# Will this change to a Trainium2 kernel pass its check?

The kernel runs 3 model parts in a row (qwen306, citri, f5) on the 8 cores of one Trainium2 chip. It is written with Tile and Bass and kept as a source tree under src/, which a build step joins into one file. The check builds it, runs it in the instruction-level simulator with the race detector on, and compares the outputs with a reference. The source before the change passes.

## The change

~~~diff
--- a/src/citri/config.py
+++ b/src/citri/config.py
@@ -7,6 +7,6 @@
 B_AT = (74, 72)
 POSITIONS = 640
 EPS = 1e-6
-WARM = {"halo": 7, "gelu": 8, "pool": (5, 8), "gate": (5, 6)}
+WARM = {"halo": 7, "gelu": 8, "pool": (2, 4), "gate": (5, 6)}
 EDGE = 52
 
--- a/src/common/attend.py
+++ b/src/common/attend.py
@@ -1,18 +1,16 @@
-from src.common import warm
 from src.common.mm import turn_blocks
 from src.common.softmax import divide, exp_rows
 class Attention:
-    def __init__(self, k, s, keys, tensors, scores, collect, room, ahead, dve_brings, free, spare, idle):
+    def __init__(self, k, s, keys, tensors, scores, collect, room, ahead, dve_brings, free, spare):
         self.k, self.s, self.keys, self.t = k, s, keys, tensors
         self.prob, self.probT, self.v = (tensors["prob0"], tensors["prob1"]), tensors["probT"], tensors["V"]
-        self.emit, self.take, self.room, self.ahead, self.dve_brings, self.free, self.spare, self.idle = scores, collect, room, ahead, dve_brings, free, spare, idle
+        self.emit, self.take, self.room, self.ahead, self.dve_brings, self.free, self.spare = scores, collect, room, ahead, dve_brings, free, spare
         self.score, self.exp, self.turned, self.back, self.mixed, self.scaled, self.out, self.acc, self.chunks = ({} for _ in range(9))
     def p(self, u):
         return self.prob[u // 2 % 2][:, u % 2, 0 : 128 * self.keys[u // 2]]
     def scores(self, u):
         self.acc[u], ready = self.room(u)
         self.s.pe.need(*ready)
-        warm.ahead(self.k, self.idle(u), self.acc[u])
         self.score[u] = self.s.pe(self.emit(u, self.acc[u]))
     def softmax(self, u):
         acc = self.acc[u][:, 0 : 128 * self.keys[u // 2]]
@@ -82,7 +80,6 @@
         self.collect(last)
         ends(self.turned[last], *self.prob)
         ends(self.exp[2 * last + 1], self.t["peak"])
-        ends(self.score[2 * last + 1], self.k.arena.warm)
         ends(self.mixed[last], self.probT, self.v)
         ends(self.scaled[last], self.t["rinv"])
         ends(self.out[last], self.t["mix"], self.k.consts.ident, *self.k.arena.psum)
--- a/src/common/warm.py
+++ b/src/common/warm.py
@@ -1,9 +1,7 @@
 def warm(k, s, n, bank):
     if n:
-        s.ends_at(s.pe(ahead(k, n, k.arena.bank(bank))), k.arena.warm, k.arena.psum[bank // 2])
-def ahead(k, n, acc):
-    cols, m = k.arena.warm[:], None
-    for _ in range(n):
-        m = k.nc.tensor.matmul(acc[:, 0:512], cols[:, 0:128], cols, start=True, stop=True)
-    return m
+        cols = k.arena.warm[:]
+        for _ in range(n):
+            m = k.nc.tensor.matmul(k.arena.bank(bank), cols[:, 0:128], cols, start=True, stop=True)
+        s.ends_at(s.pe(m), k.arena.warm, k.arena.psum[bank // 2])
 
--- a/src/f5/attention.py
+++ b/src/f5/attention.py
@@ -2,7 +2,7 @@
 from src.common.mm import blocks, chain, cols, turn_blocks
 from src.common.norm import spread_rstd
 from src.common.order import Section
-from src.common.warm import ahead, warm
+from src.common.warm import warm
 from src.f5.setup import scale_weights
 from src.f5.config import EPS, KT, QT, SCALE, WARM, source
 ALU, ACT = mybir.AluOpType, mybir.ActivationFunctionType
@@ -82,7 +82,6 @@
         for h in range(2):
             rows, bank = slice(64 * h, 64 * h + 64), self.k.arena.bank(h)
             s.pe.need(self.peak.get((i - 1, h)))
-            ahead(self.k, WARM["step"], bank)
             self.score[i, h] = s.pe(nc.tensor.matmul(bank, f["qkT"][rows, 0, 128 * i : 128 * i + 128], f["qkT"][rows, 1, :], start=True, stop=True))
         for h in range(2):
             s.dve.need(self.score[i, h])
@@ -145,9 +144,11 @@
     def run(self):
         k, s, f = self.k, self.s, self.f
         self.scores(0)
+        warm(k, s, WARM["fill"], 6)
         self.turn(0)
         self.scores(1)
         ready = self.bring()
+        warm(k, s, WARM["fill"], 6)
         for i in range(QT):
             self.columns(i)
             if i + 1 < QT:
@@ -163,7 +164,7 @@
         self.values(last, ready)
         self.collect(last - 1)
         self.collect(last)
-        s.ends_at(self.less[last], f["qkT"], f["row"], k.consts.ones, k.arena.warm)
+        s.ends_at(self.less[last], f["qkT"], f["row"], k.consts.ones)
         s.ends_at(self.turned[last], f["peak"])
         s.ends_at(self.mixed[last], f["V"], f["probT"])
         s.ends_at(self.scaled[last], f["rinv"])
--- a/src/f5/config.py
+++ b/src/f5/config.py
@@ -5,7 +5,7 @@
 EPS = 1e-6
 SCALE = 0.125
 PARTS, WIDE = 4, 256
-WARM = {"square": 4, "power": 4, "norm": 6, "gather": 8, "step": 1, "turn": 3, "mix": 16}
+WARM = {"square": 4, "power": 4, "norm": 6, "gather": 8, "turn": 3, "fill": 3, "mix": 16}
 SHIFT_A, SCALE_A, GATE_A, SHIFT_M, SCALE_M, GATE_M = range(6)
 def source(i):
     return i % 6
--- a/src/qwen306/attention.py
+++ b/src/qwen306/attention.py
@@ -3,7 +3,6 @@
 from src.qwen306.config import A_TILES, B_TILES
 from src.qwen306.qkv import STEPS, Qkv
 ORDER = (0, 1, 2, 7, 3, 6, 5, 4)
-IDLE = 2
 EARLY = 3
 BESIDE = {9: 2, 10: 2, 11: 2}
 def place_of(q, i):
@@ -37,7 +36,7 @@
         with Section(k, "qwen_attention") as s:
             self.s, self.x = s, Qkv(k, s)
             x = self.x
-            self.a = a = Attention(k, s, [i + 1 for i in ORDER], q, self.scores, self.collect, self.room, lambda u: u < 2 * EARLY or 7 in x.ev_r, lambda t: t in (3, 5), lambda kt: (x.ev_q[kt], x.ones), lambda: (a.exp[2 * EARLY - 1],), lambda u: IDLE if u > 3 else 0)
+            self.a = a = Attention(k, s, [i + 1 for i in ORDER], q, self.scores, self.collect, self.room, lambda u: u < 2 * EARLY or 7 in x.ev_r, lambda t: t in (3, 5), lambda kt: (x.ev_q[kt], x.ones), lambda: (a.exp[2 * EARLY - 1],))
             units = a.run()
             for t in range(STEPS):
                 for _ in range(BESIDE.get(t, 0)):
~~~

## Review

The change drops warm-up matmuls from the attention of src/common/attend.py and src/f5/attention.py, adds two fills on bank 6 and lowers the pool counts in src/citri/config.py. In the Columns class, who writes or reads bank 6 between scores(0) and the loop?

~~~text
$ cat -n src/f5/attention.py | sed -n '75,154p'
75	class Columns:
76	    def __init__(self, k, s):
77	        self.k, self.s, self.f = k, s, k.f
78	        self.score, self.peak, self.turned, self.row, self.less, self.exp, self.mixed, self.scaled, self.back, self.out = ({} for _ in range(10))
79	        self.even = lambda i: 2 + 2 * (i % 2)
80	    def scores(self, i):
81	        nc, f, s = self.k.nc, self.f, self.s
82	        for h in range(2):
83	            rows, bank = slice(64 * h, 64 * h + 64), self.k.arena.bank(h)
84	            s.pe.need(self.peak.get((i - 1, h)))
85	            ahead(self.k, WARM["step"], bank)
86	            self.score[i, h] = s.pe(nc.tensor.matmul(bank, f["qkT"][rows, 0, 128 * i : 128 * i + 128], f["qkT"][rows, 1, :], start=True, stop=True))
87	        for h in range(2):
88	            s.dve.need(self.score[i, h])
89	            u = 2 * i + h
90	            self.peak[i, h] = s.dve(nc.vector.tensor_reduce(out=f["peak"][:, u : u + 1], in_=self.k.arena.bank(h), axis=mybir.AxisListType.X, op=ALU.max, negate=True))
91	    def turn(self, i, free=None):
92	        nc, f, s, bank = self.k.nc, self.f, self.s, self.k.arena.bank(self.even(i))[:, 0:128]
93	        if i < 2:
94	            zero = self.k.arena.warm[:, 0:128]
95	            s.pe.need(free)
96	            s.ends_at(s.pe(nc.tensor.matmul(bank, zero, zero, start=True, stop=True)), self.k.arena.warm)
97	        s.pe.need(self.peak[i, 0], self.peak[i, 1], self.exp.get(i - 2))
98	        for h in range(2):
99	            m = nc.tensor.matmul(bank[64 * h : 64 * h + 1, :], f["peak"][:, 2 * i + h : 2 * i + h + 1], self.k.consts.ident[:], start=True, stop=True)
100	        self.turned[i] = s.pe(m)
101	        s.act.need(self.turned[i], self.less.get(i - 2))
102	        self.row[i] = s.act(nc.scalar.activation(f["row"][0:65, i % 2, :], bank[0:65, :], ACT.Copy, scale=1024.0))
103	    def columns(self, i):
104	        nc, f, s = self.k.nc, self.f, self.s
105	        s.pe.need(self.row[i])
106	        rows, banks = [slice(64 * h, 64 * h + 64) for h in range(2)], [self.k.arena.bank(self.even(i) + h) for h in range(2)]
107	        for h in range(2):
108	            one = slice(64 * h, 64 * h + 1)
109	            nc.tensor.matmul(banks[h], self.k.consts.ones[one, :], f["row"][one, i % 2, :].unsqueeze(1).to_broadcast([1, QT, 128]), start=True, stop=False)
110	        for kt in range(QT):
111	            for h in range(2):
112	                m = nc.tensor.matmul(cols(banks[h], kt), f["qkT"][rows[h], 1, 128 * kt : 128 * kt + 128], f["qkT"][rows[h], 0, 128 * i : 128 * i + 128], start=False, stop=kt == QT - 1)
113	                if kt == QT - 1:
114	                    self.less[i] = s.pe(m)
115	    def exponent(self, i):
116	        s = self.s
117	        s.act.need(self.less[i], self.mixed.get(i - 2))
118	        self.exp[i] = s.act(self.k.nc.scalar.activation(self.f["probT"][:, i % 2, :], self.k.arena.psum[1 + i % 2][:, :], ACT.Exp))
119	    def values(self, i, ready):
120	        nc, f, s = self.k.nc, self.f, self.s
121	        bank = self.k.arena.bank(6 + i % 2)[:, 0:130].rearrange("p (h n) -> p h n", h=2)
122	        s.pe.need(self.exp[i], ready, self.out.get(i - 2))
123	        for h in range(2):
124	            for kt in range(QT):
125	                m = nc.tensor.matmul(bank[:, h, :], cols(f["probT"][:, i % 2, 512 * h : 512 * h + 512], kt), f["V"][:, kt, h, 0:65], start=kt == 0, stop=kt == QT - 1)
126	        self.mixed[i] = s.pe(m)
127	        rinv = f["rinv"][:, 2 * i : 2 * i + 2]
128	        s.dve.need(self.mixed[i], self.back.get(i - 2))
129	        m = s.dve(nc.vector.reciprocal(out=rinv, in_=bank[:, :, 64]))
130	        s.dve.need(m)
131	        self.scaled[i] = s.dve(nc.vector.tensor_tensor(out=f["mix"][:, i % 2, :].rearrange("p (h n) -> p h n", h=2), in0=bank[:, :, 0:64], in1=rinv.unsqueeze(2).to_broadcast([128, 2, 64]), op=ALU.mult))
132	    def collect(self, i):
133	        nc, f, s = self.k.nc, self.f, self.s
134	        bank = self.k.arena.bank16(6 + i % 2)[:, 512:640]
135	        s.pe.need(self.scaled[i])
136	        self.back[i] = s.pe(turn_blocks(s, bank, [f["mix"][:, i % 2, :]]))
137	        s.act.need(self.back[i])
138	        self.out[i] = s.act(nc.scalar.copy(f["mS"][:, 2 * i : 2 * i + 2, :].rearrange("p s t -> p (s t)"), bank))
139	    def bring(self):
140	        nc, f, s, bank = self.k.nc, self.f, self.s, self.k.arena.bank16(5)
141	        s.act.need(s.pe(turn_blocks(s, bank, [cols(f["qb"][:, 2, :], i) for i in range(QT)])))
142	        v = s.act(nc.scalar.copy(f["V"][:, :, :, 0:64], bank[:, 0:512].rearrange("p (i h n) -> p i h n", i=QT, h=2)))
143	        s.ends_at(v, f["qb"])
144	        return v
145	    def run(self):
146	        k, s, f = self.k, self.s, self.f
147	        self.scores(0)
148	        self.turn(0)
149	        self.scores(1)
150	        ready = self.bring()
151	        for i in range(QT):
152	            self.columns(i)
153	            if i + 1 < QT:
154	                self.turn(i + 1, ready)
~~~

The order on bank 6 needs the rules of Section. What does ends_at record, does a later call replace an earlier one for the same tile, and how does need order engines?

~~~text
$ cat -n src/common/order.py | sed -n '1,80p'
1	from typing import NamedTuple
2	class Mark(NamedTuple):
3	    lane: object
4	    n: int
5	class Lane:
6	    def __init__(self, engine, sem):
7	        self.engine, self.sem, self.n, self.seen = engine, sem, 0, {}
8	    def __call__(self, inst):
9	        inst.then_inc(self.sem, 1)
10	        self.n += 1
11	        return Mark(self, self.n)
12	    def need(self, *marks):
13	        for m in marks:
14	            if m is not None and self.seen.get(m.lane, 0) < m.n:
15	                self.engine.wait_ge(m.lane.sem, m.n)
16	                self.seen[m.lane] = m.n
17	class Section:
18	    def __init__(self, kit, name):
19	        self.kit, self.name, nc = kit, name, kit.nc
20	        self.pe = Lane(nc.tensor, kit.sems["pe"])
21	        self.act = Lane(nc.scalar, kit.sems["act"])
22	        self.dve = Lane(nc.vector, kit.sems["dve"])
23	        self.pool = Lane(nc.gpsimd, kit.sems["pool"])
24	        self.sp = Lane(nc.sync, kit.sems["sp"])
25	        self.dmas, self.ends, self.done = {}, {}, {}
26	    def __enter__(self):
27	        self.guard = self.kit.tc.tile_critical(name=self.name, done=self.done)
28	        self.guard.__enter__()
29	        return self
30	    def dma(self, sem, out, in_, engine=None):
31	        lane = self.dmas.setdefault(id(sem), Lane(None, sem))
32	        (engine or self.kit.nc.sync).dma_start(out=out, in_=in_).then_inc(sem, 16)
33	        lane.n += 16
34	        return Mark(lane, lane.n)
35	    def ends_at(self, mark, *tensors):
36	        for t in tensors:
37	            self.ends[id(t)] = (t, mark)
38	    def __exit__(self, *exc):
39	        if exc[0] is None:
40	            for t, mark in self.ends.values():
41	                self.done.setdefault((mark.lane.sem, mark.n), []).append(t[:])
42	            for lane in (self.pe, self.act, self.dve, self.pool, self.sp, *self.dmas.values()):
43	                if lane.n:
44	                    self.done.setdefault((lane.sem, lane.n), [])
45	        return self.guard.__exit__(*exc)
~~~

Section.ends_at keeps one mark per tile, the latest. Before line 125 no writer of bank 6 shows on the lines read. In the rest of run, which marks end arena.warm, psum[3] and the other banks?

~~~text
$ cat -n src/f5/attention.py | sed -n '145,215p'
145	    def run(self):
146	        k, s, f = self.k, self.s, self.f
147	        self.scores(0)
148	        self.turn(0)
149	        self.scores(1)
150	        ready = self.bring()
151	        for i in range(QT):
152	            self.columns(i)
153	            if i + 1 < QT:
154	                self.turn(i + 1, ready)
155	            if i + 2 < QT:
156	                self.scores(i + 2)
157	            self.exponent(i)
158	            if i:
159	                self.values(i - 1, ready)
160	            if i > 1:
161	                self.collect(i - 2)
162	        last = QT - 1
163	        self.values(last, ready)
164	        self.collect(last - 1)
165	        self.collect(last)
166	        s.ends_at(self.less[last], f["qkT"], f["row"], k.consts.ones, k.arena.warm)
167	        s.ends_at(self.turned[last], f["peak"])
168	        s.ends_at(self.mixed[last], f["V"], f["probT"])
169	        s.ends_at(self.scaled[last], f["rinv"])
170	        s.ends_at(self.back[last], f["mix"], k.consts.ident)
171	        s.ends_at(self.peak[last, 1], k.arena.psum[0])
172	        s.ends_at(self.exp[last - 1], k.arena.psum[1])
173	        s.ends_at(self.exp[last], k.arena.psum[2])
174	        s.ends_at(self.out[last], k.arena.psum[3], f["mS"])
175	        return self.out[last]
176	def attention(k):
177	    with Section(k, "f5_attention") as s:
178	        done = Columns(k, s).run()
179	        s.sp.need(done)
180	        k.stream.pump(s, "fdown3")
~~~

The end marks of run are also needed against every other user of the warm tile. Where in src/ are warm, ahead, WARM and the idle argument used?

~~~text
$ grep -rnE 'warm|WARM|idle|IDLE|ahead' src
src/citri/mix.py:5:from src.common.warm import warm
src/citri/mix.py:6:from src.citri.config import A_AT, B_AT, C, COLS, CT, EPS, HT, TAPS, WARM
src/citri/mix.py:29:            warm(k, s, WARM["halo"], 4)
src/citri/mix.py:76:        warm(k, s, WARM["gelu"], 7)
src/citri/config.py:10:WARM = {"halo": 7, "gelu": 8, "pool": (5, 8), "gate": (5, 6)}
src/citri/gate.py:6:from src.common.warm import warm
src/citri/gate.py:8:from src.citri.config import COLS, CT, POSITIONS, WARM
src/citri/gate.py:28:        warm(k, s, WARM["pool"][b], 4)
src/citri/gate.py:41:        warm(k, s, WARM["gate"][b], 4)
src/qwen306/config.py:10:WARM = 6
src/qwen306/config.py:11:WARM_START = 8
src/qwen306/attention.py:6:IDLE = 2
src/qwen306/attention.py:40:            self.a = a = Attention(k, s, [i + 1 for i in ORDER], q, self.scores, self.collect, self.room, lambda u: u < 2 * EARLY or 7 in x.ev_r, lambda t: t in (3, 5), lambda kt: (x.ev_q[kt], x.ones), lambda: (a.exp[2 * EARLY - 1],), lambda u: IDLE if u > 3 else 0)
src/qwen306/qkv.py:3:from src.common.warm import warm
src/qwen306/qkv.py:4:from src.qwen306.config import D, EPS, HEAD, KT, SCALE, TILES, WARM_START
src/qwen306/qkv.py:52:            warm(self.k, s, WARM_START, 5)
src/qwen306/oproj.py:5:from src.common.warm import warm
src/qwen306/oproj.py:6:from src.qwen306.config import KT, OT, WARM
src/qwen306/oproj.py:42:            warm(k, s, WARM, 7)
src/common/norm.py:2:from src.common.warm import warm
src/common/norm.py:9:def rstd_diagonal(k, s, squares, ready, n, back, eps, bank, rs, diag, idle=0, spare=None):
src/common/norm.py:18:    warm(k, s, idle, spare)
src/common/norm.py:34:def spread_rstd(k, s, squares, ready, n, back, eps, bank, rs, diag, idle=0, spare=None):
src/common/norm.py:35:    _, m = rstd_diagonal(k, s, squares, ready, n, back, eps, bank, rs, diag, idle, spare)
src/common/warm.py:1:def warm(k, s, n, bank):
src/common/warm.py:3:        s.ends_at(s.pe(ahead(k, n, k.arena.bank(bank))), k.arena.warm, k.arena.psum[bank // 2])
src/common/warm.py:4:def ahead(k, n, acc):
src/common/warm.py:5:    cols, m = k.arena.warm[:], None
src/common/arena.py:14:        self.warm = self.at("warm", [P, 512], BF16, KEEP + 4480)
src/common/consts.py:21:        fills = (self.ident, 0.0), (self.mask, 0.0), (self.ones, 2.0**-10), (self.eps6, 1e-6), (self.minus_half, -0.5), (self.ones32, 1.0), (self.kit.arena.warm, 0.0), (self.rows[2], 0.0)
src/common/attend.py:1:from src.common import warm
src/common/attend.py:5:    def __init__(self, k, s, keys, tensors, scores, collect, room, ahead, dve_brings, free, spare, idle):
src/common/attend.py:8:        self.emit, self.take, self.room, self.ahead, self.dve_brings, self.free, self.spare, self.idle = scores, collect, room, ahead, dve_brings, free, spare, idle
src/common/attend.py:15:        warm.ahead(self.k, self.idle(u), self.acc[u])
src/common/attend.py:68:                if v < 2 * n and v not in self.acc and (v == u or self.ahead(v)):
src/common/attend.py:85:        ends(self.score[2 * last + 1], self.k.arena.warm)
src/f5/config.py:8:WARM = {"square": 4, "power": 4, "norm": 6, "gather": 8, "step": 1, "turn": 3, "mix": 16}
src/f5/mlp.py:5:from src.common.warm import warm
src/f5/mlp.py:6:from src.f5.config import EPS, GATE_A, GATE_M, HT, KT, PARTS, SHIFT_M, WARM, WIDE
src/f5/mlp.py:26:    warm(k, s, WARM["mix"], 5)
(52 lines in all)
~~~

The same change edits the Attention class. What do its waits look like before the edit?

~~~text
$ cat -n src/common/attend.py | sed -n '1,80p'
1	from src.common import warm
2	from src.common.mm import turn_blocks
3	from src.common.softmax import divide, exp_rows
4	class Attention:
5	    def __init__(self, k, s, keys, tensors, scores, collect, room, ahead, dve_brings, free, spare, idle):
6	        self.k, self.s, self.keys, self.t = k, s, keys, tensors
7	        self.prob, self.probT, self.v = (tensors["prob0"], tensors["prob1"]), tensors["probT"], tensors["V"]
8	        self.emit, self.take, self.room, self.ahead, self.dve_brings, self.free, self.spare, self.idle = scores, collect, room, ahead, dve_brings, free, spare, idle
9	        self.score, self.exp, self.turned, self.back, self.mixed, self.scaled, self.out, self.acc, self.chunks = ({} for _ in range(9))
10	    def p(self, u):
11	        return self.prob[u // 2 % 2][:, u % 2, 0 : 128 * self.keys[u // 2]]
12	    def scores(self, u):
13	        self.acc[u], ready = self.room(u)
14	        self.s.pe.need(*ready)
15	        warm.ahead(self.k, self.idle(u), self.acc[u])
16	        self.score[u] = self.s.pe(self.emit(u, self.acc[u]))
17	    def softmax(self, u):
18	        acc = self.acc[u][:, 0 : 128 * self.keys[u // 2]]
19	        self.exp[u] = exp_rows(self.k, self.s, self.t["peak"][:, u : u + 1], acc, self.p(u), self.score[u], self.turned.get(u // 2 - 2))
20	    def turn(self, t):
21	        s, self.chunks[t] = self.s, []
22	        s.pe.need(self.exp[2 * t], self.exp[2 * t + 1])
23	        for b in range(0, self.keys[t], 4):
24	            bank = self.k.arena.bank16(4 + b // 4)
25	            s.pe.need(*(self.back[o][b // 4] for o in (t - 1, t - 2) if o in self.back and len(self.back[o]) > b // 4))
26	            for kt in range(b, min(b + 4, self.keys[t])):
27	                for h in range(2):
28	                    at = 256 * (kt - b) + 128 * h
29	                    m = self.k.nc.tensor.transpose(bank[:, at : at + 128], self.prob[t % 2][:, h, 128 * kt : 128 * kt + 128], self.k.consts.ident[:])
30	            self.chunks[t].append(s.pe(m))
31	        self.turned[t] = self.chunks[t][-1]
32	    def bring(self, t):
33	        nc, s, self.back[t] = self.k.nc, self.s, []
34	        for b in range(0, self.keys[t], 4):
35	            on_dve = b == 0 and (self.dve_brings(t) or t > len(self.keys) - 3)
36	            mover = s.dve if on_dve else s.act
37	            mover.need(self.chunks[t][b // 4], self.mixed.get(t - 2))
38	            end = min(b + 4, self.keys[t])
39	            dst, src = self.probT[:, t % 2, 256 * b : 256 * end], self.k.arena.bank16(4 + b // 4)[:, 0 : 256 * (end - b)]
40	            self.back[t].append(mover(nc.vector.tensor_copy(dst, src) if on_dve else nc.scalar.copy(dst, src)))
41	    def bank(self, t):
42	        return self.k.arena.bank(6 + t % 2)[:, 0:260].rearrange("p (h n) -> p h n", h=2)[:, :, 0:129]
43	    def values(self, t):
44	        s, bank = self.s, self.bank(t)
45	        s.pe.need(self.out.get(t - 2), *self.back[t], *(self.spare() if t == 1 else ()))
46	        for h in range(2):
47	            for kt in range(self.keys[t]):
48	                s.pe.need(*self.free(kt))
49	                at = 256 * kt + 128 * h
50	                m = self.k.nc.tensor.matmul(bank[:, h, :], self.probT[:, t % 2, at : at + 128], self.v[:, kt, 0:129], start=kt == 0, stop=kt == self.keys[t] - 1)
51	        self.mixed[t] = s.pe(m)
52	    def divide(self, t):
53	        mix = self.t["mix"][:, t % 2, :].rearrange("p (h n) -> p h n", h=2)
54	        self.scaled[t] = divide(self.k, self.s, self.bank(t), self.t["rinv"][:, 2 * t : 2 * t + 2], mix, (self.mixed[t], self.out.get(t - 2)))
55	    def collect(self, t):
56	        s, mix, acc = self.s, self.t["mix"][:, t % 2, :], self.k.arena.bank16(6 + t % 2)[:, 528:784]
57	        s.pe.need(self.scaled[t])
58	        s.act.need(s.pe(turn_blocks(s, acc, [mix[:, 0:128], mix[:, 128:256]])))
59	        self.out[t] = self.take(t, acc)
60	    def behind(self, t, h):
61	        for lag, step in ((1, self.bring), (2, self.divide)) if h else ((2, self.values), (1, self.turn), (3, self.collect)):
62	            if t >= lag:
63	                step(t - lag)
64	    def run(self):
65	        n, ends = len(self.keys), self.s.ends_at
66	        for u in range(2 * n):
67	            for v in (u, u + 1):
68	                if v < 2 * n and v not in self.acc and (v == u or self.ahead(v)):
69	                    self.scores(v)
70	            self.softmax(u)
71	            self.behind(u // 2, u % 2)
72	            yield u
73	        last = n - 1
74	        self.turn(last)
75	        self.values(last - 1)
76	        self.bring(last)
77	        self.divide(last - 1)
78	        self.collect(last - 2)
79	        self.values(last)
80	        self.collect(last - 1)
~~~

In f5 the fills precede values(0) at line 159 on the PE, and turn(1) at line 154 re-marks arena.warm after them; Attention.run lines 65-80 showed the order, not room. The room and the emit function passed to Attention are still unread. What does room return for a unit, what does emit write, and do the removed matmuls fill columns that are read?

~~~text
$ cat -n src/qwen306/attention.py | sed -n '1,75p'
1	from src.common.attend import Attention
2	from src.common.order import Section
3	from src.qwen306.config import A_TILES, B_TILES
4	from src.qwen306.qkv import STEPS, Qkv
5	ORDER = (0, 1, 2, 7, 3, 6, 5, 4)
6	IDLE = 2
7	EARLY = 3
8	BESIDE = {9: 2, 10: 2, 11: 2}
9	def place_of(q, i):
10	    if i in A_TILES:
11	        j = 2 * (i - 3)
12	        return q["mixSA"][:, j : j + 2], 2
13	    j = 16 * B_TILES.index(i)
14	    return q["mixSB"][:, :, :, j : j + 16], 8
15	class Woven:
16	    def __init__(self, k):
17	        self.k = k
18	    def scores(self, u, acc):
19	        nc, q, c = self.k.nc, self.k.q, self.k.consts
20	        i, h = ORDER[u // 2], u % 2
21	        n = 128 * (i + 1)
22	        for c0 in range(0, n, 512):
23	            c1 = min(c0 + 512, n)
24	            nc.tensor.matmul(acc[:, c0:c1], q["qkT"][:, h, 128 * i : 128 * i + 128], q["qkT"][:, 2, c0:c1], start=True, stop=c1 < n)
25	        return nc.tensor.matmul(acc[:, n - 128 : n], c.ident[:], c.mask[:], start=False, stop=True)
26	    def collect(self, t, acc):
27	        dst, ns = place_of(self.k.q, ORDER[t])
28	        return self.s.act(self.k.nc.scalar.copy(dst, acc.rearrange("p (h s t) -> p s h t", h=2, s=ns)))
29	    def room(self, u):
30	        x, exp, ar = self.x, self.a.exp, self.k.arena
31	        keys = x.ev_r[ORDER[u // 2]]
32	        if u < 2 * EARLY:
33	            return ar.bank(7 * (u % 2)), (keys, exp.get(u - 2), x.ev_t[7])
34	        return ar.psum[u % 2], (keys, exp.get(u - 2), exp.get(u - 3), x.ev_r[7], x.ev_q[7], x.ev_q[6])
35	    def run(self):
36	        k, q = self.k, self.k.q
37	        with Section(k, "qwen_attention") as s:
38	            self.s, self.x = s, Qkv(k, s)
39	            x = self.x
40	            self.a = a = Attention(k, s, [i + 1 for i in ORDER], q, self.scores, self.collect, self.room, lambda u: u < 2 * EARLY or 7 in x.ev_r, lambda t: t in (3, 5), lambda kt: (x.ev_q[kt], x.ones), lambda: (a.exp[2 * EARLY - 1],), lambda u: IDLE if u > 3 else 0)
41	            units = a.run()
42	            for t in range(STEPS):
43	                for _ in range(BESIDE.get(t, 0)):
44	                    next(units)
45	                x.step(t)
46	            x.close()
47	            for _ in units:
48	                pass
49	            s.ends_at(a.score[15], q["qkT"], k.consts.mask)
50	            s.ends_at(a.out[3], q["mixSB"])
51	            s.ends_at(a.out[7], q["mixSA"])
~~~

Room uses banks 0, 7 and psum 0-1, with emit writing start=True over all keys. Qkv shares the section of the Attention class. Which marks of Qkv end arena.warm and psum[2]?

~~~text
$ cat -n src/qwen306/qkv.py | sed -n '1,80p'
1	from concourse import mybir
2	from src.common.mm import chain, cols, turn_blocks
3	from src.common.warm import warm
4	from src.qwen306.config import D, EPS, HEAD, KT, SCALE, TILES, WARM_START
5	from src.qwen306.plan import QKV
6	ALU, ACT = mybir.AluOpType, mybir.ActivationFunctionType
7	STEPS = TILES + 4
8	EAGER = 2
9	TURN_X, TURN_HEADS, PROJECT = (0, 7), 1, (2, 3, 4)
10	class Qkv:
11	    def __init__(self, k, s):
12	        self.k, self.s, st = k, s, k.q["stat"]
13	        self.ssx, self.ex, self.rx, self.eex = (st[:, 8 * i : 8 * i + 8] for i in range(4))
14	        self.ssh = st[:, 32:56].rearrange("p (i h) -> p i h", h=3)
15	        self.w, self.scaled = {n: k.stream.use(s, f"w{n}")[0].t for n, _, _ in QKV}, {}
16	        self.ws = {n: k.q[f"ws{n}"] for n, _, _ in QKV}
17	        self.pe_t, self.ev_t, self.pe_q, self.ev_q, self.roped, self.pe_r, self.ev_r, self.rstd, self.qk, self.ee, self.sums, self.head_r = ({} for _ in range(12))
18	    def step(self, t):
19	        if t == 1:
20	            self.project(0)
21	        if t < TILES:
22	            self.turn_x(t)
23	        if t == 0:
24	            self.ones = self.s.dve(self.k.nc.vector.memset(self.k.q["V"][:, :, 128:129], 1.0))
25	            self.scale_weights()
26	        if 2 <= t <= TILES:
27	            self.project(t - 1)
28	        if t == 1:
29	            self.gains()
30	        if t < TILES:
31	            self.row_stats(t)
32	        if 2 <= t < TILES + 2:
33	            self.normed(t - 2)
34	        if t == 2:
35	            self.rope_tables()
36	        if 3 <= t < TILES + 3:
37	            self.rotate(t - 3)
38	        if t >= 4:
39	            self.turn_heads(t - 4)
40	    def turn_x(self, i):
41	        nc, q, s = self.k.nc, self.k.q, self.s
42	        bank = self.k.arena.bank16(TURN_X[i % 2])
43	        s.pe.need(self.ev_t.get(i - 2))
44	        self.pe_t[i] = s.pe(turn_blocks(s, bank, [q[f"xin{i}"][:, kk::8] for kk in range(KT)]))
45	        s.dve.need(self.pe_t[i], self.pe_q.get(i - 4))
46	        out = q["xT"][:, i % 4]
47	        if i < EAGER:
48	            self.ev_t[i] = s.dve(nc.vector.tensor_tensor(out=out, in0=bank.rearrange("p (k n) -> p k n", k=KT), in1=q["ga"][:].unsqueeze(2).to_broadcast([128, KT, 128]), op=ALU.mult))
49	        else:
50	            self.ev_t[i] = s.dve(nc.vector.tensor_copy(out.rearrange("p k n -> p (k n)"), bank))
51	        if i == 0:
52	            warm(self.k, s, WARM_START, 5)
53	    def row_stats(self, i):
54	        nc, q, s = self.k.nc, self.k.q, self.s
55	        col = lambda ap: ap[:, i : i + 1]
56	        x, junk, who = q[f"xin{i}"][:], q[f"junkx{i % 2}"][:], (s.act, s.dve)[i % 2]
57	        who.need(self.rstd.get(i - 2))
58	        if i % 2:
59	            a = s.dve(nc.vector.scalar_tensor_tensor(out=junk, in0=x, scalar=1.0, in1=x, op0=ALU.mult, op1=ALU.mult, accum_out=col(self.ssx)))
60	        else:
61	            a = s.act(nc.scalar.activation(junk, x, ACT.Square, accum_out=col(self.ssx)))
62	        s.pool.need(a)
63	        a = s.pool(nc.gpsimd.tensor_scalar(out=col(self.ex), in0=col(self.ssx), scalar1=1.0 / D, scalar2=EPS, op0=ALU.mult, op1=ALU.add))
64	        s.pool.need(a)
65	        self.ee[i] = s.pool(nc.gpsimd.tensor_scalar(out=col(self.eex), in0=col(self.ex), scalar1=EPS, scalar2=None, op0=ALU.mult))
66	        self.rstd[i] = s.pool(nc.gpsimd.tensor_tensor(out=col(self.rx), in0=col(self.ex), in1=self.k.consts.minus_half[:], op=ALU.pow))
67	    def scale_weights(self):
68	        nc, q, s = self.k.nc, self.k.q, self.s
69	        for name, _, n in QKV:
70	            for kk in range(KT):
71	                w, ws, g = cols(self.w[name], kk, n), cols(self.ws[name], kk, n), q["ga"][:, kk : kk + 1]
72	                if name == "v":
73	                    m = s.act(nc.scalar.activation(ws, w, ACT.Copy, scale=g))
74	                else:
75	                    m = s.dve(nc.vector.tensor_scalar(out=ws, in0=w, scalar1=g, scalar2=None, op0=ALU.mult))
76	            self.scaled[name] = m
77	    def gains(self):
78	        k, s, gain = self.k, self.s, self.k.arena.bank(5)[:, 0:256]
79	        k.consts.turn_rows(s, 0, 6, ())
80	        for j, n in enumerate(("g_qn", "g_kn")):
~~~

The earlier list of warm users was cut at 40 of 52 lines. Which WARM keys does the rest of f5 read, "step" among them?

~~~text
$ grep -rnE 'warm|WARM|ahead' src/f5
src/f5/config.py:8:WARM = {"square": 4, "power": 4, "norm": 6, "gather": 8, "step": 1, "turn": 3, "mix": 16}
src/f5/mlp.py:5:from src.common.warm import warm
src/f5/mlp.py:6:from src.f5.config import EPS, GATE_A, GATE_M, HT, KT, PARTS, SHIFT_M, WARM, WIDE
src/f5/mlp.py:26:    warm(k, s, WARM["mix"], 5)
src/f5/mlp.py:49:    warm(k, s, WARM["square"], 5)
src/f5/attention.py:5:from src.common.warm import ahead, warm
src/f5/attention.py:7:from src.f5.config import EPS, KT, QT, SCALE, WARM, source
src/f5/attention.py:21:        wide, m = spread_rstd(k, s, [f["sq"][:, i % 6, :] for i in range(KT)], [sq[i % 6 // 3] for i in range(KT)], 64, 1.0, EPS, 7, f["rs"], f["dg"], WARM["power"], 4)
src/f5/attention.py:22:        warm(k, s, WARM["norm"], 4)
src/f5/attention.py:36:    warm(k, s, WARM["gather"], 5)
src/f5/attention.py:52:        warm(k, s, WARM["turn"], 5)
src/f5/attention.py:63:    warm(k, s, WARM["turn"], 5)
src/f5/attention.py:85:            ahead(self.k, WARM["step"], bank)
src/f5/attention.py:94:            zero = self.k.arena.warm[:, 0:128]
src/f5/attention.py:96:            s.ends_at(s.pe(nc.tensor.matmul(bank, zero, zero, start=True, stop=True)), self.k.arena.warm)
src/f5/attention.py:166:        s.ends_at(self.less[last], f["qkT"], f["row"], k.consts.ones, k.arena.warm)
~~~

The key "step" is read at line 85 alone in f5. The f5 scores alternate rows 0-63 and 64-127, and the new code sets score h=0 and h=1 side by side. Does a library file check row tiles, banks and what separates them?

~~~text
$ grep -rnE 'row tiles?\b|row.tile' lib/concourse
(library or docs, not printed)
~~~

The search pointed to race_detector.pyi line 47, on PE matmuls that belong to distinct row tiles and write one place. What exactly does the race detector treat as unordered there, and does it touch increments?

~~~text
$ cat -n lib/concourse/race_detector.pyi | sed -n '20,95p'
(library or docs, not printed)
~~~

The stub of race_detector.pyi, lines 44-49, describes PsumBankConflict as accesses by two engines, reads counted, to the same bank of PSUM inside one quadrant of 32 partitions without an order between them, or writes there by PE matmuls of different row tiles; it did not show how increments of neighbouring row tiles are judged. With that left open, does the run of the changed kernel bear out the weighing below?

## Verdict

1. The change removes matmuls before scores in qwen and f5, adds two f5 fills on bank 6 and shortens a citri fill on bank 4 to 2 and 4 matmuls.
2. Bank 6 in f5: both fills precede columns(0); the bank is next written by values(0) (lines 121-126, start=True), on the same PE. psum[3] still ends at out[last], line 174, since ends_at keeps the latest mark (order.py 37).
3. The f5 warm tile: turn(1), line 96, follows both fills and marks it at its last read in this section. In qwen the mark of turn_x(0), qkv.py line 52, remains.
4. Waits: no need call is removed. emit writes the read columns with start=True; the f5 scores write whole banks. Marks are numbered at build time, so extra PE increments shift no wait.
5. Citri: the fill stays nonzero, so its tiles and marks exist as before.
6. Names: "step" is read at line 85 alone in f5, and that line goes.
7. Row tiles: scores of h=0 and h=1 now stand side by side on rows 0-63 and 64-127, in banks 0 and 1, so no bank is shared. Whether an increment could overtake the other is open; nothing read says so. This weighs most, and the likely outcome is that it does not fire.

Forecast: passes.

## The check

~~~text
tile_stack_qwen306_citri_f5.py: 33 modules, 1891 lines
Relative error of output 0 in the simulator: 3.041e-03
Relative error of output 1 in the simulator: 3.585e-03
Relative error of output 2 in the simulator: 4.443e-03
1 passed
~~~

## What the pass rests on

The run passed, so the row tiles left open did not fire in the check. The choice of bank for the fills carries the new code, since the fill after scores(0) has no need call of its own. What does the check report when that fill lands in a bank still being read?

The first f5 fill is safe through its bank: nothing in the section touches bank 6 before the fills, and values(0) follows on the same PE. Bank 1 holds the scores of h=1, which the DVE tensor_reduce of scores(0) reads; the PE waits for that peak only later, in turn(0). With bank 1 the fill overwrites the scores with nothing ordering it behind the read, so the race detector should report a conflict between PE write and DVE read.

~~~diff
--- a/src/f5/attention.py
+++ b/src/f5/attention.py
@@ -144,7 +144,7 @@
     def run(self):
         k, s, f = self.k, self.s, self.f
         self.scores(0)
-        warm(k, s, WARM["fill"], 6)
+        warm(k, s, WARM["fill"], 1)
         self.turn(0)
         self.scores(1)
         ready = self.bring()
~~~

A PSUM bank conflict is likely: the race detector should raise PsumBankConflict in f5_attention between the fill matmul on the PE and the DVE tensor_reduce of scores(0), both in the psum pair0 tensor, bank 1.

~~~text
tile_stack_qwen306_citri_f5.py: 33 modules, 1891 lines
E   concourse.bass_interp.WorkerRaceCondition: Worker process crashed during simulation: 1 (exit code 1), 2 (exit code 1), 4 (exit code 1), 5 (exit code 1), 6 (exit code 1), 8 (exit code 1)
E   Worker 1 raised bass_rust.PsumBankConflict: PSUM bank conflict (core 0): DVE READ(pair0) and the earlier PE WRITE(pair0) both use PSUM bank 1, partitions 0-31, and nothing orders them: the earlier instruction is PE instruction #1998 and engine DVE is only synchronized with PE instructions through #1995. Two engines may not access one 2048-byte PSUM bank within the same 32-partition quadrant at the same time, reads included and whether or not their bytes overlap (here partitions 0-127 on PE and 0-127 on DVE): the bank is one single-ported RAM per partition and the hardware does not arbitrate. On trn2 the NEFF runs to completion and NRT reports TRAINIUM_NC_ERROR_TYPE_PSUM_COLLISION (NRT_EXEC_COMPLETED_WITH_ERR, code 1004), a colliding read can return corrupted data and a colliding Activation or DVE write is mostly dropped; measured for every pairing of a PE write, an Activation read or write and a DVE read or write in one block, clean across quadrants and across banks. Order the two with a semaphore wait, or put them on different banks. (neuron-cc's scheduler fences such pairs, in 
E   Prior Instruction I-8691 :  PE Matmult out=[dt.float32@pair0_set+512:[[1024, 128], [1, 512]]] in=[dt.bfloat16@timed_kernel/warm_96_set:[[512, 128], [1, 512]], dt.bfloat16@timed_kernel/warm_96_set:[[512, 128], [1, 128]]] start_tensor_calc=True stop_tensor_calc=True tile_size=(128, 128) tile_position=(0, 0)  update:S[lane_pe]++1 layer=timed_kernel
E   Current Instruction I-8688 : DVE TensorReduce wait:S[lane_pe]>=156 out=[dt.bfloat16@timed_kernel/f_peak_234_set+1:[[8, 128], [1, 1]]] in=[dt.float32@pair0_set+512:[[1024, 128], [1, 512]]] op=AluOpType.max axis=AxisListType.X negate=True  update:S[lane_dve]++1 layer=timed_kernel
E   Prior WRITE AP: PhysicalAccessPattern(ap=[[1024, 128], [1, 512]], offset=512, dtype=dt.float32, dynamic_ap_info=None, memref='pair0', memsetref='pair0_set', shape_register=None, bass_ap=None)
E   Current READ AP: PhysicalAccessPattern(ap=[[1024, 128], [1, 512]], offset=512, dtype=dt.float32, dynamic_ap_info=None, memref='pair0', memsetref='pair0_set', shape_register=None, bass_ap=None)
E   Prior Instruction Traceback:
E     File "test_sim_stack_qwen306_citri_f5.py", line 1161, in test_tile_stack_qwen306_citri_f5
E       _rtest()
E     File "test_sim_stack_qwen306_citri_f5.py", line 867, in test_tile_stack_qwen306_citri_f5
E       _ret = tile_stack_qwen306_citri_f5_kernel(tc, ins, outs)
E     File "src/main.py:12, in tile_stack_qwen306_citri_f5_kernel
E       schedule__run(common_kit__Kit(tc, ins, outs, stack))
E     File "src/schedule.py:33, in schedule__run
E       schedule__f5(k)
E     File "src/schedule.py:78, in schedule__f5
E       f5_attention__attention(k)
E     File "src/f5/attention.py:179, in f5_attention__attention
E       done = f5_attention__Columns(k, s).run()
E     File "src/f5/attention.py:147, in run
E       common_warm__warm(k, s, f5_config__WARM["fill"], 1)
E     File "src/common/warm.py:5, in common_warm__warm
E       m = k.nc.tensor.matmul(k.arena.bank(bank), cols[:, 0:128], cols, start=True, stop=True)
E   Current Instruction Traceback:
E     File "test_sim_stack_qwen306_citri_f5.py", line 1161, in test_tile_stack_qwen306_citri_f5
E       _rtest()
E     File "test_sim_stack_qwen306_citri_f5.py", line 867, in test_tile_stack_qwen306_citri_f5
E       _ret = tile_stack_qwen306_citri_f5_kernel(tc, ins, outs)
E     File "src/main.py:12, in tile_stack_qwen306_citri_f5_kernel
E       schedule__run(common_kit__Kit(tc, ins, outs, stack))
E     File "src/schedule.py:33, in schedule__run
E       schedule__f5(k)
E     File "src/schedule.py:78, in schedule__f5
E       f5_attention__attention(k)
E     File "src/f5/attention.py:179, in f5_attention__attention
E       done = f5_attention__Columns(k, s).run()
E     File "src/f5/attention.py:146, in run
E       self.scores(0)
E     File "src/f5/attention.py:89, in scores
E       self.peak[i, h] = s.dve(nc.vector.tensor_reduce(out=f["peak"][:, u : u + 1], in_=self.k.arena.bank(h), axis=f5_attention__mybir.AxisListType.X, op=f5_attention__ALU.max, negate=True))
E   (The other workers' errors are in this exception's `raised`, and on stderr.)
1 failed
~~~

## Why

In src/f5/attention.py the two added fills write bank 6, in psum[3], without a need call of their own. In Columns, bank 6 is otherwise used from values(0) on, which follows both fills on the PE. With the first fill moved to bank 1, the check raised PsumBankConflict: nothing ordered the PE fill's write to pair0 and the DVE tensor_reduce of scores(0), which reads that bank. The runs do not isolate the second fill, the adjacent row-tile scores, the matmuls removed from qwen and f5, or the shorter citri fills; the passing run covers them only together. In f5 attention, filler matmuls held where they wrote a bank after a wait for its previous reader, or a bank with no earlier reader in the section, and one failed where nothing ordered it with the bank's reader.

Read before the verdict: src/f5/attention.py:75-154, src/common/order.py:1-80, src/f5/attention.py:145-215, src/common/attend.py:1-80, src/qwen306/attention.py:1-75, src/qwen306/qkv.py:1-80, lib/concourse/race_detector.pyi:20-95.
